# Will this change to a Trainium2 kernel pass its check?

The kernel runs 3 model parts in a row (swinl, fnetl, tinyllama) on the 8 cores of one Trainium2 chip. It is written with Tile and Bass and kept as a source tree under src/, which a build step joins into one file. The check builds it, runs it in the instruction-level simulator with the race detector on, and compares the outputs with a reference. The source before the change passes.

## The change

~~~diff
--- a/src/schedule.py
+++ b/src/schedule.py
@@ -52,6 +52,8 @@
     stream.issue(gate_up_loads[:12])
     swinl.attention(kn)
     warm.spin(kn, 20, 5)
+    stream.gate(kn["late_all"][:, 0, :])
+    stream.issue(gate_up_loads[12:])
     ex.open(PHASES[1])
     proj.early(kn)
     tables.use(kn, tables.GELU)
@@ -63,17 +65,19 @@
     fold.unit(kn, 0, 0)
     prep.fold(kn, 6)
     dft.negate_sin(kn)
-    fold.unit(kn, 1, 0)
+    for c in range(2):
+        fold.unit(kn, 1, c)
+    fold.unit(kn, 0, 1)
     swinl.late(kn)
     warm.spin(kn, 6, 6)
     swinl.late_sum(kn, [lambda: swinl.early_up(kn, (0, 3), (0,)), lambda: swinl.early_up(kn, (0, 3), (1,))])
     dft.tokens(kn, "last", (1, 2, 3))
-    fold.unit(kn, 0, 1)
+    fold.unit(kn, 0, 2)
     swinl.early_up(kn, (0, 3), (2,))
     swinl.early_up(kn, (3, 5))
     tables.use(kn, tables.LN_EXP)
     dft.features(kn, "last", 4)
-    fold.unit(kn, 1, 1)
+    fold.unit(kn, 1, 2)
     dft.tokens(kn, "rest", (1, 2, 3), behind="v_last")
     norms.center(kn, "last", 0)
     swinl.early_down(kn, 0, (6, 7))
@@ -83,20 +87,17 @@
     f_mlp.up(kn, "last", (3, 4))
     f_mlp.down(kn, "last", 0, kn.new("part3"), (5, 6), "vs")
     sums.send(kn, 3)
-    stream.gate(kn["got3"])
-    stream.issue(gate_up_loads[12:])
     tables.use(kn, tables.LN_EXP)
-    fold.unit(kn, 0, 2)
-    fold.unit(kn, 1, 2)
+    fold.unit(kn, 0, 3)
+    fold.unit(kn, 1, 3)
     ps = sums.total(kn, 3, 0)
     sums.norm(kn, 3, ps, 7, kn.new("z_own")[:])
     handover.send(kn, 7)
     dft.features(kn, "rest", 1, behind="zT")
+    ex.open(PHASES[2])
+    stream.issue(f_load.bias_rows(kn, (0, 1, 2)), SMALL)
     stream.gate(kn["zT"][:, 0, :])
-    stream.issue(down_loads[:4])
-    fold.unit(kn, 0, 3)
-    fold.unit(kn, 1, 3)
-    ex.open(PHASES[2])
+    stream.issue(down_loads)
     gate_up.begin(kn)
     gate_up.in_order(kn)
     ps0 = gate_up.matmuls(kn, 0, lambda: gate_up.mean_square(kn))
@@ -107,8 +108,6 @@
     norms.center(kn, "rest", 4)
     tables.use(kn, tables.LN_EXP)
     gate_up.turn_and_send(kn, 1)
-    stream.gate(kn["hid_all1"][:, 0, :])
-    stream.issue(down_loads[4:])
     for r, banks in ((2, (0, 1)), (3, (2, 3)), (4, (5, 6))):
         swinl.early_down(kn, r, banks)
     norms.square_rest(kn)
@@ -116,7 +115,6 @@
     tables.use(kn, tables.GELU)
     s_sums.send_rows_late(kn, "hid_all1")
     swinl.send_early_parts(kn, None)
-    stream.issue(f_load.bias_rows(kn, (0, 1, 2)), SMALL)
     f_mlp.up(kn, "rest", (4, 5))
     tables.use(kn, tables.LN_EXP)
     for ch in range(3):
~~~

## Review

No result stands before this one. The change moves the gate on got3 to a gate on late_all, moves the down_loads and bias row issues, and reorders fold.unit. What does the whole of src/schedule.py say about the order around these lines, and where are gate_up_loads and down_loads set?

~~~text
$ cat -n src/schedule.py | sed -n '1,80p'
1	from contextlib import ExitStack
2	from src.common import consts, tables, warm
3	from src.common.stream import FIRST, SMALL
4	from src.common.context import Kernel
5	from src.fnetl import dft, norms, out, prep, sums
6	from src.fnetl import load as f_load
7	from src.fnetl import mlp as f_mlp
8	from src.fnetl import plan as f_plan
9	from src.swinl import layer as swinl
10	from src.swinl import proj, spread
11	from src.swinl import load as s_load
12	from src.swinl import plan as s_plan
13	from src.swinl import sums as s_sums
14	from src.tinyllama import down, fold, gate_up, handover
15	from src.tinyllama import load as t_load
16	from src.tinyllama import plan as t_plan
17	PHASES = (
18	    ["spread0", "spread1", "spread2", "late_all"],
19	    ["early_all", "late_got0", "late_got1", "late_got2", "g_all_last", "v_last", "g_all_rest", "got3", "v_rest", "zT"],
20	    ["hid_all0", "hid_all1", "x_rows", *(f"early_got{r}" for r in range(5)), "got0", "got1", "got2", "y0_rows", "y2"],
21	    [f"rest_all{c}" for c in range(3)],
22	)
23	PLAN = {**consts.PLAN, **warm.PLAN, **s_plan.PLAN, **f_plan.PLAN, **t_plan.PLAN}
24	def run(tc, ins, outs):
25	    with ExitStack() as stack:
26	        kn = Kernel(tc, ins, outs, stack, PLAN)
27	        stack.enter_context(tc.manual_schedule())
28	        stages(kn)
29	def stages(kn):
30	    stream, ex = kn.stream, kn.ex
31	    tables.use(kn, tables.LN_EXP)
32	    stream.issue(s_load.tokens(kn))
33	    stream.issue(s_load.small(kn), FIRST, kn.nc.scalar)
34	    consts.make(kn)
35	    warm.make(kn)
36	    warm.spin(kn, 10, 7)
37	    ex.open(PHASES[0])
38	    stream.issue(s_load.head_weights(kn, ("w_q", "w_k")))
39	    swinl.begin(kn)
40	    warm.spin(kn, 4, 7)
41	    stream.issue(s_load.bias(kn, 0))
42	    stream.issue(s_load.head_weights(kn, ("w_v",)))
43	    stream.issue(s_load.bias(kn, 1))
44	    stream.issue(s_load.bias(kn, 2))
45	    stream.issue(s_load.spread_tokens(kn))
46	    stream.issue(s_load.late_small(kn), SMALL)
47	    stream.issue(s_load.weights(kn, ("w_o", "w_up", "w_down")))
48	    spread.perm(kn)
49	    stream.issue(f_load.small(kn) + t_load.small(kn), SMALL)
50	    stream.issue(f_load.weights(kn))
51	    gate_up_loads, down_loads = t_load.gate_up(kn), t_load.down(kn)
52	    stream.issue(gate_up_loads[:12])
53	    swinl.attention(kn)
54	    warm.spin(kn, 20, 5)
55	    ex.open(PHASES[1])
56	    proj.early(kn)
57	    tables.use(kn, tables.GELU)
58	    proj.send_early(kn)
59	    stream.issue(f_load.bias_rows(kn, (3,)), SMALL)
60	    prep.columns(kn)
61	    t_load.columns(kn)
62	    prep.constants(kn)
63	    fold.unit(kn, 0, 0)
64	    prep.fold(kn, 6)
65	    dft.negate_sin(kn)
66	    fold.unit(kn, 1, 0)
67	    swinl.late(kn)
68	    warm.spin(kn, 6, 6)
69	    swinl.late_sum(kn, [lambda: swinl.early_up(kn, (0, 3), (0,)), lambda: swinl.early_up(kn, (0, 3), (1,))])
70	    dft.tokens(kn, "last", (1, 2, 3))
71	    fold.unit(kn, 0, 1)
72	    swinl.early_up(kn, (0, 3), (2,))
73	    swinl.early_up(kn, (3, 5))
74	    tables.use(kn, tables.LN_EXP)
75	    dft.features(kn, "last", 4)
76	    fold.unit(kn, 1, 1)
77	    dft.tokens(kn, "rest", (1, 2, 3), behind="v_last")
78	    norms.center(kn, "last", 0)
79	    swinl.early_down(kn, 0, (6, 7))
80	    norms.scale(kn, "last", 5)
~~~

The lines show PHASES at 17 to 22, loads made at line 51 and the first 12 gate_up_loads issued at 52, but not the contents of the loads. What follows from line 80 to the end of src/schedule.py, and which order stood around the moved gates and issues?

~~~text
$ cat -n src/schedule.py | sed -n '80,150p'
80	    norms.scale(kn, "last", 5)
81	    tables.use(kn, tables.GELU)
82	    swinl.early_down(kn, 1, (1, 2))
83	    f_mlp.up(kn, "last", (3, 4))
84	    f_mlp.down(kn, "last", 0, kn.new("part3"), (5, 6), "vs")
85	    sums.send(kn, 3)
86	    stream.gate(kn["got3"])
87	    stream.issue(gate_up_loads[12:])
88	    tables.use(kn, tables.LN_EXP)
89	    fold.unit(kn, 0, 2)
90	    fold.unit(kn, 1, 2)
91	    ps = sums.total(kn, 3, 0)
92	    sums.norm(kn, 3, ps, 7, kn.new("z_own")[:])
93	    handover.send(kn, 7)
94	    dft.features(kn, "rest", 1, behind="zT")
95	    stream.gate(kn["zT"][:, 0, :])
96	    stream.issue(down_loads[:4])
97	    fold.unit(kn, 0, 3)
98	    fold.unit(kn, 1, 3)
99	    ex.open(PHASES[2])
100	    gate_up.begin(kn)
101	    gate_up.in_order(kn)
102	    ps0 = gate_up.matmuls(kn, 0, lambda: gate_up.mean_square(kn))
103	    tables.use(kn, tables.SILU)
104	    gate_up.hidden(kn, 0, ps0)
105	    ps1 = gate_up.matmuls(kn, 1, lambda: gate_up.turn_and_send(kn, 0))
106	    gate_up.hidden(kn, 1, ps1)
107	    norms.center(kn, "rest", 4)
108	    tables.use(kn, tables.LN_EXP)
109	    gate_up.turn_and_send(kn, 1)
110	    stream.gate(kn["hid_all1"][:, 0, :])
111	    stream.issue(down_loads[4:])
112	    for r, banks in ((2, (0, 1)), (3, (2, 3)), (4, (5, 6))):
113	        swinl.early_down(kn, r, banks)
114	    norms.square_rest(kn)
115	    norms.scale_rest(kn, (4, 7))
116	    tables.use(kn, tables.GELU)
117	    s_sums.send_rows_late(kn, "hid_all1")
118	    swinl.send_early_parts(kn, None)
119	    stream.issue(f_load.bias_rows(kn, (0, 1, 2)), SMALL)
120	    f_mlp.up(kn, "rest", (4, 5))
121	    tables.use(kn, tables.LN_EXP)
122	    for ch in range(3):
123	        f_mlp.down(kn, "rest", ch, kn.new(f"part{ch}"), ((0, 1), (2, 3), (4, 5))[ch], "vs")
124	        sums.send(kn, ch)
125	    s_sums.early(kn, (2, 3), "vs")
126	    s_sums.send_rows_early(kn)
127	    y2 = down.begin(kn)
128	    down.half(kn, y2, 0)
129	    sums.rest_rows(kn, (4, 5))
130	    down.half(kn, y2, 1)
131	    down.finish(kn, y2)
132	    s_sums.rows_late(kn, kn.nc.scalar)
133	    s_sums.rows_early(kn, kn.nc.sync)
134	    ex.open(PHASES[3])
135	    out.send_rest(kn)
136	    handover.y1_rows(kn, 0, "s")
137	    out.y1_rest(kn, (kn.nc.sync, kn.nc.scalar))
138	    ex.close()
~~~

The first lines left the meaning of stream.gate and stream.issue open. Where in src/ are gate and issue set?

~~~text
$ grep -rnE 'def (gate|issue|open|unit|new|late|late_sum|own)\b|^(FIRST|SMALL)|stream\.gate' src
src/swinl/sums.py:4:def late(kn, r, ps, eng):
src/swinl/config.py:19:FIRST_LATE = 5
src/swinl/layer.py:24:def late(kn):
src/swinl/layer.py:32:def late_sum(kn, between):
src/schedule.py:86:    stream.gate(kn["got3"])
src/schedule.py:95:    stream.gate(kn["zT"][:, 0, :])
src/schedule.py:110:    stream.gate(kn["hid_all1"][:, 0, :])
src/common/stream.py:10:    def issue(self, loads, ring=LONG, queue=None):
src/common/stream.py:19:    def gate(self, tile):
src/common/exchange.py:7:    def open(self, names):
src/common/context.py:11:    def new(self, name):
src/tinyllama/fold.py:4:def unit(kn, i, c):
~~~

The schedule has three stream.gate lines, 86, 95 and 110, and the grep placed gate at src/common/stream.py line 19 and issue at line 10. On which engine and queue do gate and issue run, and what does a gate wait for?

~~~text
$ cat -n src/common/stream.py | sed -n '1,60p'
1	from src.common.kinds import BF16
2	LONG, SMALL, FIRST, GATE = "long", "small", "first", "gate"
3	RINGS = {LONG: 8, SMALL: 6, FIRST: 4, GATE: 4}
4	class Stream:
5	    def __init__(self, kn):
6	        self.kn = kn
7	        self.rings = {r: [kn.tc.alloc_semaphore(f"{r}{i}") for i in range(n)] for r, n in RINGS.items()}
8	        self.count = dict.fromkeys(RINGS, 0)
9	        self.scratch = kn.nc.dram_tensor("stream_gate", [16, 2], BF16)
10	    def issue(self, loads, ring=LONG, queue=None):
11	        queue = queue or self.kn.nc.sync
12	        for tile, parts, *more in loads:
13	            sem = self.rings[ring][self.count[ring] % RINGS[ring]]
14	            self.count[ring] += 1
15	            whole = tile[:, :] if tile is self.scratch else tile[:]
16	            with self.kn.tc.tile_critical(done={(sem, 16 * len(parts)): [whole, *more]}):
17	                for out, src in parts:
18	                    queue.dma_start(out=out, in_=src).then_inc(sem, 16)
19	    def gate(self, tile):
20	        at = self.count[GATE]
21	        self.issue([(self.scratch, [(self.scratch[at : at + 1, :], tile[0:1, 0:2])])], GATE)
~~~

The lines showed that gate issues a DMA on nc.sync through the ring GATE of 4 semaphores, copying two values from row 0 of the tile into stream_gate. What does src/common/exchange.py do at open, and which semaphore does a received tile use?

~~~text
$ cat -n src/common/exchange.py | sed -n '1,80p'
1	from contextlib import ExitStack
2	from src.common.kinds import GROUP
3	from src.common.order import wait_for
4	class Exchange:
5	    def __init__(self, kn):
6	        self.kn, self.block, self.sems, self.marks, self.phase = kn, None, {}, {}, 0
7	    def open(self, names):
8	        kn = self.kn
9	        self.close()
10	        self.block, self.phase = ExitStack(), self.phase + 1
11	        outs = [kn.new(n)[:] for n in names]
12	        self.cc = self.block.enter_context(
13	            kn.tc.collective(replica_groups=GROUP, shared_outs=outs, sems=len(names), stream=f"phase{self.phase % 2}")
14	        )
15	        self.sems = dict(zip(names, self.cc.sems))
16	    def close(self):
17	        if self.block is not None:
18	            self.block.close()
19	            self.block = None
20	    def _send(self, name, out, mine, behind, **pattern):
21	        inc = self.cc.remote_dma_broadcast_einops(out, mine, remote_sem=self.sems[name], **pattern)
22	        if behind is not None:
23	            wait_for(self.kn.tc, self.cc.last_trigger, self.marks[behind], "send behind an arrival")
24	        self.marks[name] = self.cc.wait_inc(self.sems[name], inc, acquire=[out])
25	    def gather(self, name, mine, behind=None):
26	        self._send(name, self.kn[name][:], mine, behind, repeat="R p f -> S p R f")
27	    def scatter_rows(self, name, mine, rows=None, behind=None):
28	        out = self.kn[name][:] if rows is None else self.kn[name][:rows]
29	        self._send(name, out, mine, behind, rearrange="R (S p) n -> S (R p) n")
30	    def slices(self, name, mine):
31	        self._send(name, self.kn[name][:], mine, None, rearrange="R p S f -> S p R f")
32	    def columns(self, name, mine, behind=None):
33	        self._send(name, self.kn[name][:], mine, behind, repeat="R p j f -> S p j R f")
34	    def rows(self, name, mine):
35	        self._send(name, self.kn[name][:], mine, None, repeat="R p f -> S (R p) f")
~~~

The lines showed that open closes the old collective, then makes the named tiles with kn.new and enters a new collective; the wait after a send is cc.wait_inc. The contents of the loads stand open. What do the lines of src/tinyllama/load.py show of the gate_up and down lists, their lengths and their tiles?

~~~text
$ cat -n src/tinyllama/load.py | sed -n '1,70p'
1	import concourse.bass as bass
2	from src.common.kinds import CORES
3	from src.tinyllama.config import CHUNK, D, HALF, OUT, RUN, ZK
4	def small(kn):
5	    kn.nc.gpsimd.memset(kn.new("t_mean")[:], 2.0 / D)
6	    for n in range(2):
7	        kn.nc.gpsimd.memset(kn.new(f"t_hidT{n}")[:], 0.0)
8	    run, g = kn.new("t_run"), kn.ins["tinyllama_g_m"]
9	    half = D // 2
10	    return [(run, [(run[:, i * ZK : (i + 1) * ZK], g[i * half : (i + 1) * half].rearrange("(p k) -> p k", k=ZK)) for i in range(2)])]
11	def columns(kn):
12	    kn.t_g = kn.new("t_cols")
13	    kn.nc.vector.tensor_copy(kn.t_g[:], kn["t_run"][:])
14	def gate_up(kn):
15	    out, half = [], ZK // CHUNK
16	    for c in range(half):
17	        for i, n in enumerate(("gate", "up")):
18	            src = kn.ins["tinyllama_w_" + n][:, :].rearrange("(h p k) n -> h p k n", h=2, k=ZK)
19	            for h in range(2):
20	                t = kn.new(f"wg{i}{c + h * half}")
21	                out.append((t, [(t[:], src[h][:, c * CHUNK : (c + 1) * CHUNK, :])]))
22	    return out
23	def down(kn):
24	    out, full, w = [], HALF // 3, kn.ins["tinyllama_w_down"]
25	    for n in range(2):
26	        for i in range(CORES // RUN):
27	            t, first = kn.new(f"wd{n}{i}"), (2 * i * RUN + n) * HALF * OUT
28	            runs = bass.AP(w, first, [[3 * OUT, full], [2 * HALF * OUT, RUN], [1, 3 * OUT]])
29	            last = bass.AP(w, first + 3 * full * OUT, [[OUT, 1], [2 * HALF * OUT, RUN], [1, OUT]])
30	            out.append((t, [(t[:full].rearrange("p r c o -> p r (c o)"), runs), (t[full : full + 1, :, 0, :], last)]))
31	    return out
~~~

The plan of the tinyllama tiles stands open too. What do lines 1 to 80 of src/tinyllama/plan.py show of sizes and lifetimes?

~~~text
$ cat -n src/tinyllama/plan.py | sed -n '1,80p'
1	from src.common.kinds import BF16, CORES, F32, P
2	from src.tinyllama.config import CHUNK, HALF, KT, OUT, RUN, SH, TOK, ZK
3	PLAN = {
4	    "t_run": ([P, KT], BF16, "start", "f_dft"),
5	    "t_cols": ([P, KT], F32, "s_proj", "t_up"),
6	    "t_mean": ([P, 1], BF16, "start", "t_up"),
7	    "zT_own": ([P, ZK, SH], BF16, "f_sum", "f_sum"),
8	    "z_own": ([P, 256], BF16, "f_sum", "f_sum"),
9	    "zT": ([P, CORES, ZK * SH], BF16, "s_proj", "t_up"),
10	    "z": ([P, ZK, TOK], BF16, "t_up", "t_rest"),
11	    "z_sq": ([P, ZK, TOK], BF16, "t_up", "t_up"),
12	    "t_rms": ([TOK, 3], F32, "t_up", "t_up"),
13	    "t_silu": ([TOK, 2, HALF], F32, "t_up", "t_up"),
14	    "t_hid": ([TOK, 2, HALF], BF16, "t_up", "t_up"),
15	    "t_out": ([TOK, OUT], BF16, "t_down", "t_down"),
16	    "y2": ([TOK, CORES, OUT], BF16, "t_up", "end"),
17	    "y1_rows": ([TOK, ZK * P], BF16, "t_rest", "end"),
18	}
19	for _i in range(2):
20	    PLAN[f"t_hidT{_i}"] = ([P, 3, TOK], BF16, "start", "t_mid")
21	    PLAN[f"hid_all{_i}"] = ([P, CORES, 3 * TOK], BF16, "t_up", "t_down")
22	for _i in range(2):
23	    for _c in range(KT // CHUNK):
24	        PLAN[f"wg{_i}{_c}"] = ([P, CHUNK, 2 * HALF], BF16, "start", "t_up")
25	    for _c in range(CORES // RUN):
26	        PLAN[f"wd{_i}{_c}"] = ([P, RUN, 3, OUT], BF16, "start", "t_down")
~~~

PLAN gives wg and wd tiles lifetimes from start to t_up and t_down; zT starts at s_proj. Which engine does fold.unit use, and what does it read and write?

~~~text
$ cat -n src/tinyllama/fold.py | sed -n '1,60p'
1	from src.common.kinds import ACT, ALU
2	from src.tinyllama.config import CHUNK, ZK
3	HALFWAY = ZK // CHUNK
4	def unit(kn, i, c):
5	    first, second = kn[f"wg{i}{c}"], kn[f"wg{i}{c + HALFWAY}"]
6	    for k in range(CHUNK):
7	        at, g = second[:, k, :], kn.t_g[:, ZK + c * CHUNK + k : ZK + c * CHUNK + k + 1]
8	        kn.nc.scalar.activation(at, at, ACT.Copy, scale=g)
9	    for k in range(CHUNK):
10	        at, g = first[:, k, :], kn.t_g[:, c * CHUNK + k : c * CHUNK + k + 1]
11	        kn.nc.vector.scalar_tensor_tensor(at, at, g, second[:, k, :], ALU.mult, ALU.add)
~~~

fold.unit runs on nc.scalar and nc.vector. What late_all waits on stands open. Which lines of src/swinl/proj.py send late_all and early_all, and in which order on which engines?

~~~text
$ cat -n src/swinl/proj.py | sed -n '1,60p'
1	from src.common import evac, norm
2	from src.common.kinds import ACT, ALU, BF16, F32, P
3	from src.common.turn import turn_runs
4	from src.swinl.config import HALVES, KT, LATE, SH
5	BANKS, TURN_BANKS = (6, 7), (0, 1)
6	def begin(kn):
7	    nc = kn.nc
8	    kn.o_ps = [kn.psum("o_ps", [P, b - a], F32, BANKS[n]) for n, (a, b) in enumerate(HALVES)]
9	    for ps, (a, b) in zip(kn.o_ps, HALVES):
10	        nc.tensor.matmul(ps[:], kn["one_row"][:], kn["s_flat"][:, a:b], start=True, stop=False)
11	        nc.tensor.matmul(ps[:], kn["perm"][:], kn["x_mine"][:, a:b], start=False, stop=False)
12	        for k in (0, 1, 3, 4):
13	            nc.tensor.matmul(ps[:], kn["mixT"][:, k, :], kn["w_o"][:, k, a:b], start=False, stop=False)
14	def finish(kn):
15	    nc, mv = kn.nc, kn["mv"][:, 2]
16	    for n, (ps, (a, b)) in enumerate(zip(kn.o_ps, HALVES)):
17	        for k in (2, 5):
18	            nc.tensor.matmul(ps[:], kn["mixT"][:, k, :], kn["w_o"][:, k, a:b], start=False, stop=k == KT - 1)
19	        norm.part_stats(nc, kn["bn"][:, 2], n, ps[:])
20	    norm.finish_stats(nc, kn["bn"][:, 2], mv, kn["eps5"][:])
21	    h2 = kn.new("h2")
22	    nc.vector.scalar_tensor_tensor(mv[:, 3:4], mv[:, 0:1], -1.0, mv[:, 2:3], ALU.mult, ALU.mult)
23	    (a, b), (c, d) = HALVES
24	    norm.apply(nc, h2[:, c:d], kn.o_ps[1][:], mv)
25	    nc.scalar.activation(h2[:, a:b], kn.o_ps[0][:], ACT.Identity, bias=mv[:, 3:4], scale=mv[:, 2:3])
26	def turn(kn):
27	    nc, g, b = kn.nc, kn.s_runs2["swinl_g_m"], kn.s_runs2["swinl_b_m"]
28	    late, early = kn.new("h2_late"), kn.new("h2_early")
29	    kn.h2_ps = [kn.psum("h2_ps", [P, 3, P], BF16, bank) for bank in TURN_BANKS]
30	    for i in range(2):
31	        turn_runs(nc, kn.h2_ps[i], kn["h2"], kn["ident"], range(3 * i, 3 * i + 3), KT)
32	    for j in range(3):
33	        for i, eng in enumerate("vs"):
34	            k = 3 * i + j
35	            src = kn.h2_ps[i][:, j, :96].rearrange("p (r t) -> p r t", t=32)[:, :, :SH]
36	            evac.affine(nc, eng, late[:, k, :].rearrange("p (r t) -> p r t", t=SH), src, g[:, k : k + 1], b[:, k : k + 1])
37	    kn.ex.gather("late_all", late[:].rearrange("p k t -> p (k t)"))
38	def early(kn):
39	    nc, g, b, out = kn.nc, kn.s_runs2["swinl_g_m"], kn.s_runs2["swinl_b_m"], kn["h2_early"]
40	    for j in range(3):
41	        for i, eng in enumerate("vs"):
42	            k = 3 * i + j
43	            src = kn.h2_ps[i][:, j, :96].rearrange("p (r t) -> p r t", t=32)[:, :, SH:]
44	            evac.affine(nc, eng, out[:, k, : LATE * SH].rearrange("p (r t) -> p r t", t=SH), src, g[:, k : k + 1], b[:, k : k + 1])
45	            evac.affine(nc, eng, out[:, k, LATE * SH :], kn.h2_ps[i][:, j, 96:], g[:, k : k + 1], b[:, k : k + 1])
46	    x1b = kn.new("x1b")
47	    for ps, (a, b) in zip(kn.o_ps, HALVES):
48	        nc.vector.tensor_tensor(x1b[:, a:b], ps[:], kn["b_down"][:, a:b], ALU.add)
49	def send_early(kn):
50	    kn.ex.gather("early_all", kn["h2_early"][:].rearrange("p k t -> p (k t)"), behind="late_all")
~~~

proj.turn sends late_all at line 37. The place where late_all is sent in the order of swinl.attention stands open. Which functions of src/swinl/layer.py call proj and spread?

~~~text
$ cat -n src/swinl/layer.py | sed -n '1,60p'
1	from src.common import vectors
2	from src.common.kinds import F32, P
3	from src.swinl import mlp, norms, order, proj, qkv, spread, sums
4	from src.swinl.attention import Attention
5	from src.swinl.config import BLOCKS, BLOCKS2, EARLY, FT, LATE, MT, RUNS, RUNS2
6	def begin(kn):
7	    norms.first_stats(kn)
8	    cols = vectors.runs(kn, kn["s_run"], kn.new("s_runs"), RUNS)
9	    norms.first_turn(kn, cols)
10	    kn.s_cols = vectors.blocks(kn, kn["s_rows"], kn.new("s_cols"), BLOCKS, 7, MT)
11	    qkv.begin(kn)
12	def second_vectors(kn):
13	    kn.s_cols2 = vectors.blocks(kn, kn["s_rows2"], kn.new("s_cols2"), BLOCKS2, 7)
14	    kn.s_runs2 = vectors.runs(kn, kn["s_run2"], kn.new("s_runs2"), RUNS2)
15	def attention(kn):
16	    at = Attention(kn)
17	    order.run(kn, at, lambda: second_vectors(kn))
18	    spread.slides(kn)
19	    spread.sel16(kn)
20	    proj.begin(kn)
21	    at.mix_turn(2, 2, "vs")
22	    proj.finish(kn)
23	    proj.turn(kn)
24	def late(kn):
25	    kn.new("hid_late"), kn.new("hid_early")
26	    for m in range(FT):
27	        mlp.up(kn, "late", (0, LATE), m, 2 + m)
28	    for r in range(LATE):
29	        out = kn.new(f"late_part{r}")
30	        mlp.down(kn, "late", r, out, ((5, 0), (1, 2), (3, 4))[r], "vs")
31	        mlp.send_late(kn, r, out)
32	def late_sum(kn, between):
33	    ps = kn.psum("x_ps", [P, LATE, P], F32, 5)
34	    kn.new("x")
35	    for r in range(LATE):
36	        sums.late(kn, r, ps, "v")
37	        if r < len(between):
38	            between[r]()
39	def early_up(kn, tiles, ms=range(FT)):
40	    for m in ms:
41	        mlp.up(kn, "early", tiles, m, (6, 7, 0)[m])
42	def early_down(kn, r, banks):
43	    mlp.down(kn, "early", r, kn.new(f"early_part{r}"), banks, "vs")
44	def send_early_parts(kn, behind):
45	    for r in range(EARLY):
46	        mlp.send_early(kn, r, kn[f"early_part{r}"], behind if r == 0 else None)
~~~

proj.turn sends late_all ahead of proj.early. Other hazards: tile lifetimes, the sync queue order. The tile and lifetime of the bias rows that moved ahead of gate_up.begin stand open. What do the lines of src/fnetl/load.py show of bias_rows?

~~~text
$ cat -n src/fnetl/load.py | sed -n '1,50p'
1	from src.common import vectors
2	from src.fnetl.config import BLOCKS, QUAD, RUNS, SH
3	from src.swinl.load import blocks, runs
4	def weights(kn):
5	    names = (("w_m0down", "f_down"), ("cos_d", "cd0"), ("cos_t", "ct0"), ("sin_d", "cd1"), ("sin_t", "ct1"), ("w_m0up", "f_up"))
6	    out = []
7	    for n, tile in names:
8	        t = kn.new(tile)
9	        order = runs if tile == "f_down" else blocks
10	        out.append((t, [(t[:], order(kn.ins["fnetl_" + n]))]))
11	    return out
12	def small(kn):
13	    quad, parts = kn.new("quad_g"), []
14	    kn.nc.gpsimd.memset(quad[:], 0.0)
15	    for i, n in enumerate(("fnetl_g_b0", "fnetl_b_b0")):
16	        for j in range(4):
17	            src = kn.ins[n][j * QUAD : (j + 1) * QUAD].partition_broadcast(SH)
18	            parts.append((quad[32 * j : 32 * j + SH, i, :], src))
19	    rest = kn.new("rest_g")
20	    wide = [(rest[:, i, :], kn.ins[n][:].partition_broadcast(96)) for i, n in enumerate(("fnetl_g_b0", "fnetl_b_b0"))]
21	    return [vectors.load_blocks(kn, kn.new("f_rows"), BLOCKS), vectors.load_runs(kn, kn.new("f_run"), RUNS), (quad, parts), (rest, wide)]
22	def bias_rows(kn, chunks):
23	    out = []
24	    for i in chunks:
25	        got, rows = kn[f"got{i}"], (kn.ins["fnetl_b_m0down"], kn.ins["fnetl_b_a0"])
26	        out.append((got, [(got[96 + j : 97 + j, :], v[:].unsqueeze(0)) for j, v in enumerate(rows)]))
27	    return out
~~~

The lifetimes of the fnetl tiles stand open. Which stages does src/fnetl/plan.py give to the bias row tiles and their neighbours?

~~~text
$ cat -n src/fnetl/plan.py | sed -n '1,80p'
1	from src.common.kinds import BF16, CORES, F32, P
2	from src.fnetl.config import CH, D, FF, FT, KT, LAST, QUAD, SH, TOK, TT
3	PLAN = {
4	    "cd0": ([P, KT, P], BF16, "start", "f_sum"),
5	    "cd1": ([P, KT, P], BF16, "start", "f_sum"),
6	    "ct0": ([P, TT, TOK], BF16, "start", "f_norm"),
7	    "ct1": ([P, TT, TOK], BF16, "start", "f_norm"),
8	    "f_up": ([P, KT, FF], BF16, "start", "t_down"),
9	    "f_down": ([P, FT, D], BF16, "start", "t_down"),
10	    "f_run": ([P, FT], BF16, "start", "f_dft"),
11	    "f_runs": ([P, FT], F32, "s_proj", "f_norm"),
12	    "f_rows": ([16, P], BF16, "start", "f_dft"),
13	    "f_cols": ([P, 16], F32, "s_proj", "f_norm"),
14	    "f_bcol": ([P, KT], BF16, "s_proj", "f_dft"),
15	    "f_bias": ([P, FT], F32, "s_proj", "t_down"),
16	    "diag": ([P, KT, P], BF16, "s_proj", "t_down"),
17	    "mean_w": ([P, P], BF16, "start", "t_up"),
18	    "sel": ([98, 32], BF16, "start", "end"),
19	    "quad_mean": ([P, P], F32, "start", "f_sum"),
20	    "quad_g": ([P, 2, QUAD], BF16, "start", "f_sum"),
21	    "g_last": ([P, 2, CH], BF16, "f_dft", "f_dft"),
22	    "xT_last": ([P, CH], BF16, "f_dft", "f_dft"),
23	    "g_all_last": ([P, CORES, 2 * CH], BF16, "s_proj", "f_dft"),
24	    "vT_last": ([P, CH], BF16, "f_dft", "f_norm"),
25	    "g_rest": ([P, 2, LAST], BF16, "f_norm", "f_mlp"),
26	    "xT_rest": ([P, LAST], BF16, "f_norm", "f_sum"),
27	    "g_all_rest": ([P, CORES, 2 * LAST], BF16, "s_proj", "f_sum"),
28	    "vT_rest": ([P, LAST], BF16, "f_sum", "t_up"),
29	    "v_last": ([P, KT, CH], BF16, "s_proj", "f_norm"),
30	    "v_rest": ([P, KT, LAST], BF16, "s_proj", "t_up"),
31	    "c_last": ([P, KT, CH], BF16, "f_norm", "f_norm"),
32	    "c_rest": ([P, KT, LAST], BF16, "t_up", "t_up"),
33	    "sq_last": ([P, KT, CH], BF16, "f_norm", "f_norm"),
34	    "sq_rest": ([P, KT, LAST], BF16, "t_up", "t_up"),
35	    "r_last": ([P, CH], F32, "f_norm", "f_norm"),
36	    "mean_rest": ([P, LAST], F32, "t_up", "t_up"),
37	    "r_rest": ([CH, 3], F32, "t_up", "t_up"),
38	    "r_diag": ([CH, 3, CH], F32, "t_up", "t_up"),
39	    "ones_f32": ([CH, P], F32, "start", "t_up"),
40	    "n_last": ([P, KT, CH], BF16, "f_norm", "f_mlp"),
41	    "n_rest": ([P, KT, LAST], BF16, "t_up", "t_down"),
42	    "hid_last": ([P, FT, CH], BF16, "f_mlp", "f_mlp"),
43	    "hid_rest": ([P, FT, LAST], BF16, "t_mid", "t_down"),
44	    "rest_g": ([96, 2, D], BF16, "start", "t_rest"),
45	    "rest_bn": ([96, 2, 6], F32, "t_rest", "t_rest"),
46	    "rest_mv": ([96, 8], F32, "t_rest", "t_rest"),
47	    "rest_y": ([96, D], F32, "t_rest", "t_rest"),
48	    "rest_out": ([96, D], BF16, "t_rest", "end"),
49	}
50	for _i in range(4):
51	    _last = _i == 3
52	    PLAN[f"part{_i}"] = ([CH, D], BF16, "f_mlp" if _last else "t_down", "f_sum" if _last else "t_rest")
53	    PLAN[f"got{_i}"] = ([98, D], BF16, "s_proj" if _last else "t_up", "f_sum" if _last else "t_rest")
54	for _i in range(3):
55	    PLAN[f"rest_all{_i}"] = ([CH, D], BF16, "t_rest", "end")
56	PLAN["q_bn3"] = ([P, 6], F32, "f_sum", "f_sum")
57	PLAN["q_mv3"] = ([P, 8], F32, "f_sum", "f_sum")
58	PLAN["q_n3"] = ([P, QUAD], F32, "f_sum", "f_sum")
59	PLAN["sel_wide"] = ([CH, CORES, SH], F32, "start", "s_mlp")
~~~

The read of late_all by the gate stays open. The other hazards closed on lines that were read. Does the changed kernel pass the check?

## Verdict

1. The change gates gate_up_loads[12:] on late_all instead of got3, issues down_loads together behind zT, moves bias_rows(0, 1, 2) ahead of that gate and moves fold units.
2. Memory: wg and wd live from start (src/tinyllama/plan.py 24, 26), so earlier loads share bytes with no earlier tile. got0 to got2 live from t_up and are made by open(PHASES[2]), which stands ahead of the moved bias rows.
3. Semaphores: the order of loads within the rings LONG and SMALL stays.
4. Fold: each unit still runs once, and c = 0, 1, 2 need loads of the first 12 (load.py 16 to 21), issued at line 52.
5. Queue: late_all is sent in proj.turn, ahead of the new gate; zT is sent ahead of its gate. The bias rows stand ahead of zT's gate. No wait on a later instruction was found.
6. The risk that weighs most: stream.py line 21 lists the scratch alone, so a writer of late_all's bytes may miss the gate's read. Placement was not computed; this stays open. The old gates read their tiles likewise, so a race is likely absent.

Forecast: passes.

## The check

~~~text
tile_stack_swinl_fnetl_tinyllama.py: 44 modules, 1343 lines
Relative error of output 0 in the simulator: 4.618e-03
Relative error of output 1 in the simulator: 6.334e-03
Relative error of output 2 in the simulator: 7.782e-03
1 passed
~~~

## What the pass rests on

The check passed with relative errors up to 7.782e-03. The new gate reads late_all at a place that stands after swinl.attention, where proj.turn announces the arrival. Which lines of lib/ treat a read of a tile that no traced instruction has written yet, at the build or in the simulator?

~~~text
$ grep -rnE 'uninitialized|never written|unwritten|read before (it is|any) writ|no writer' lib/concourse/bass_interp.py
(library or docs, not printed)
~~~

The build's treatment stands open beside the simulator's. Which lines of tile.py speak of a tile that is read and was not written?

~~~text
$ grep -rnE 'uninit|never written|unwritten|not been written|no write|before any write' lib/concourse/tile.py
(nothing)
~~~

The exact lines of the changed schedule are needed for a patch. What do the lines of src/schedule.py around the gate and the issues now read?

~~~text
$ grep -rnE 'stream\.(gate|issue)|swinl\.attention|fold\.unit|ex\.open|warm\.spin' src/schedule.py
32:    stream.issue(s_load.tokens(kn))
33:    stream.issue(s_load.small(kn), FIRST, kn.nc.scalar)
36:    warm.spin(kn, 10, 7)
37:    ex.open(PHASES[0])
38:    stream.issue(s_load.head_weights(kn, ("w_q", "w_k")))
40:    warm.spin(kn, 4, 7)
41:    stream.issue(s_load.bias(kn, 0))
42:    stream.issue(s_load.head_weights(kn, ("w_v",)))
43:    stream.issue(s_load.bias(kn, 1))
44:    stream.issue(s_load.bias(kn, 2))
45:    stream.issue(s_load.spread_tokens(kn))
46:    stream.issue(s_load.late_small(kn), SMALL)
47:    stream.issue(s_load.weights(kn, ("w_o", "w_up", "w_down")))
49:    stream.issue(f_load.small(kn) + t_load.small(kn), SMALL)
50:    stream.issue(f_load.weights(kn))
52:    stream.issue(gate_up_loads[:12])
53:    swinl.attention(kn)
54:    warm.spin(kn, 20, 5)
55:    stream.gate(kn["late_all"][:, 0, :])
56:    stream.issue(gate_up_loads[12:])
57:    ex.open(PHASES[1])
61:    stream.issue(f_load.bias_rows(kn, (3,)), SMALL)
65:    fold.unit(kn, 0, 0)
69:        fold.unit(kn, 1, c)
70:    fold.unit(kn, 0, 1)
72:    warm.spin(kn, 6, 6)
75:    fold.unit(kn, 0, 2)
80:    fold.unit(kn, 1, 2)
91:    fold.unit(kn, 0, 3)
92:    fold.unit(kn, 1, 3)
97:    ex.open(PHASES[2])
98:    stream.issue(f_load.bias_rows(kn, (0, 1, 2)), SMALL)
99:    stream.gate(kn["zT"][:, 0, :])
100:    stream.issue(down_loads)
132:    ex.open(PHASES[3])
~~~

The grep printed lines 53 to 57: the gate on late_all stands behind swinl.attention, which reaches the gather in proj.turn. The library greps gave no answer on unwritten reads. Does the check catch the gate's read of late_all when the gate is traced ahead of swinl.attention?

The new gate is traced behind swinl.attention, where proj.turn sends late_all through gather, which calls wait_inc with acquire on it. That acquire makes the gate's DMA on nc.sync wait for the arrival. With the gate ahead of swinl.attention no earlier arrival is announced on late_all, so the DMA waits for no arrival there and reads from row 0 of a tile that lives from start and that no load writes. The run should stop with a read of unwritten SBUF, likely on the stream_gate copy.

~~~diff
--- a/src/schedule.py
+++ b/src/schedule.py
@@ -50,9 +50,9 @@
     stream.issue(f_load.weights(kn))
     gate_up_loads, down_loads = t_load.gate_up(kn), t_load.down(kn)
     stream.issue(gate_up_loads[:12])
+    stream.gate(kn["late_all"][:, 0, :])
     swinl.attention(kn)
     warm.spin(kn, 20, 5)
-    stream.gate(kn["late_all"][:, 0, :])
     stream.issue(gate_up_loads[12:])
     ex.open(PHASES[1])
     proj.early(kn)
~~~

The check fails with a bad read: the gate's DMA on nc.sync reads bytes of late_all that are uninitialized, before any arrival; a refusal by the build or a data race on late_all is less likely.

~~~text
tile_stack_swinl_fnetl_tinyllama.py: 44 modules, 1343 lines
E   concourse.bass_interp.WorkerFailure: Worker process crashed during simulation: 1 (exit code 1), 2 (exit code 1), 3 (exit code 1), 4 (exit code 1), 5 (exit code 1), 6 (exit code 1), 7 (exit code 1), 8 (exit code 1)
E   Worker 1 raised RuntimeError: Attempt to read data for sbuf tensor late_all_15_160 (id: 19) accessed memory that's uninitialized [len(self.mem_ids) = 224]
E   caused by RuntimeError: in instruction I-483: OpDebugInfo(OpDebugInfoData { op_name: None, tensorizer_id: None, filename: Some("tile_stack_swinl_fnetl_tinyllama.py"), lineno: Some(31), bass_funcname: Some("common_stream__Stream.issue"), kernel_name: Some("test_tile_stack_swinl_fnetl_tinyllama:timed_kernel"), 
E   (The other workers' errors are in this exception's `raised`, and on stderr.)
1 failed
~~~

## Why

In the changed src/schedule.py the gate on late_all stands behind swinl.attention, whose last step, proj.turn, gathers late_all; Exchange._send then calls cc.wait_inc with late_all in acquire. By that method's docstring in lib/concourse/tile.py, a core's later reads and writes of buffers in acquire, which the peers wrote, wait for the arrivals; the gate's DMA on nc.sync is such a read. With that one line moved ahead of swinl.attention, worker 1 raised a read of uninitialized memory of late_all, in an instruction from Stream.issue. The runs do not isolate the other moves, among them the bias rows, the joined down_loads, the fold order and `ex.open(PHASES[2])`, which now stands ahead of zT's gate. In these runs the check passed with each gate traced behind the send of its tile, and failed with the late_all gate traced ahead of its send.

Read before the verdict: src/schedule.py:1-80, src/schedule.py:80-150, src/common/stream.py:1-60, src/common/exchange.py:1-80, src/tinyllama/load.py:1-70, src/tinyllama/plan.py:1-80, src/tinyllama/fold.py:1-60, src/swinl/proj.py:1-60, src/swinl/layer.py:1-60, src/fnetl/load.py:1-50, src/fnetl/plan.py:1-80.
